# Will this change to a Trainium2 kernel pass its check?

The kernel runs 3 model parts in a row (ditl, santa, persimmon) on the 8 cores of one Trainium2 chip. It is written with Tile and Bass and kept as a source tree under src/, which a build step joins into one file. The check builds it, runs it in the instruction-level simulator with the race detector on, and compares the outputs with a reference. The source before the change passes.

## The change

~~~diff
--- a/src/santa/layer.py
+++ b/src/santa/layer.py
@@ -91,10 +91,8 @@
         ffn.up(env, m, 1, 3, env.b_up)
         env.stream.pause()
         out.add_bias(env, m, 0, 4)
-def down(env, cc, slot, g, nb, i, between=None, then=None):
+def down(env, cc, slot, g, nb, i, between=None):
     part, = ffn.down(env, env.santa, g, nb, i, between)
-    if then:
-        then(env)
     owners(cc, slot, getattr(env.santa, f"z{nb}"), part)
     env.stream.sent(part)
 def owners(cc, slot, z, part):
@@ -125,7 +123,7 @@
     ready = []
     def total(slot, g, nbs, b, stats=None):
         return lambda s: ready.extend(sends(env, slot, g, nbs, ffn.add_up(env, m, s, g, nbs, b, stats)))
-    with tc.collective(replica_groups=ALL, shared_outs=[c.hp[:], c.hs[:], c.xr[:], env.y1[1][:, :, :, :], m.z0[:]], sems=8) as cc:
+    with tc.collective(replica_groups=ALL, shared_outs=[c.hp[:], c.hs[:], c.xr[:], env.y1[1][:, :, :, :]], sems=8) as cc:
         ffn.up(env, m, 0, 1, env.b_up, {1: total((2, 6), 1, (1, 3), 7, c.work)})
         stream.pause()
         ditl.store(env, 5)
@@ -133,8 +131,8 @@
         ffn.up(env, m, 0, 2, env.b_up, {0: persimmon.level(env), 1: persimmon.norm(env)})
         stream.pause()
         persimmon.share(env, cc, 0, 7)
+        persimmon.share_rows(env, cc, 4)
         exchange.to_core_0(env, cc, *env.later, *ready)
-        persimmon.share_rows(env, cc, 4)
         ffn.up(env, m, 0, 3, env.b_up)
         stream.pause()
         stream.behind(c.h, c.hp)
@@ -142,12 +140,15 @@
         persimmon.load_output(env)
         store(env, 1, 0)
         store(env, 1, 2)
-        down(env, cc, 3, 0, 0, 0, persimmon.project(env), persimmon.rotate)
+        part, = ffn.down(env, m, 0, 0, 0, persimmon.project(env))
+        persimmon.rotate(env)
+    landing = [m.z0[:], m.z1[:], m.z2[:], m.z3a[:], m.z3b[:], c.mixes[:], c.ys[:], env.y1[0][:, :, :, :]]
+    with tc.collective(replica_groups=ALL, shared_outs=landing, sems=12) as cc:
+        ready.clear()
+        owners(cc, 3, m.z0, part)
+        stream.sent(part)
         store(env, 1, 1)
         store(env, 1, 3)
-    landing = [m.z1[:], m.z2[:], m.z3a[:], m.z3b[:], c.mixes[:], c.ys[:], env.y1[0][:, :, :, :]]
-    with tc.collective(replica_groups=ALL, shared_outs=landing, sems=11) as cc:
-        ready.clear()
         def steps(*fs):
             def f(s, t):
                 for g in fs:
@@ -158,11 +159,12 @@
             ready.clear()
         down(env, cc, 0, 0, 2, 1, persimmon.score(env))
         persimmon.base(env)
-        down(env, cc, 1, 0, 1, 2, steps({2: total((4, 5), 0, (0, 2), 4)}, persimmon.weigh(env)))
-        send()
+        down(env, cc, 1, 0, 1, 2, persimmon.weigh(env))
+        ffn.down(env, m, 0, 3, 3, steps(persimmon.collect(env), {0: total((4, 5), 0, (0, 2), 4), 2: total((6,), 0, (1,), 5)}), last=True)
+        early, ready[:] = ready[:2], ready[2:]
+        exchange.to_core_0(env, cc, *early)
         for nb in (0, 2):
             store(env, 0, nb)
-        ffn.down(env, m, 0, 3, 3, steps(persimmon.collect(env), {2: total((6,), 0, (1,), 5)}), last=True)
         owners(cc, 2, m.z3a, m.part03a)
         persimmon.mix(env, cc, 3)
         owners(cc, 8, m.z3b, m.part03b)
~~~

## Review

The diff moves the z0 scatter (owners), stream.sent(part) and two stores from the first to the second collective of block_0 in src/santa/layer.py. Which slots do total and sends name before the change?

~~~text
$ cat -n src/santa/layer.py | sed -n '60,139p'
60	            env.nc.tensor.wait_ge(s.dve.sem, s.dve.n)
61	            one.turn(s, gains)
62	            s.free(s.dve, *env.arena.banks(0))
63	            s.free(s.act, m.cols, *env.arena.banks(2))
64	            rest.free_own(s)
65	        exchange.gather(cc, 2, m.h2s1a[:], m.h21a[:], "R p k i -> S p R k i")
66	        exchange.settle(env, m.h21a)
67	        exchange.gather(cc, 5, m.h2s1b[:], m.h21b[:], "R p k i -> S p R k i")
68	        out.products(env, rest, 6, 1, (4, 5, 6, 7))
69	        persimmon.coefficients(env)
70	        persimmon.turn_keys(env, range(4), 0, (0, 1))
71	        out.add_bias(env, m, 1, 2, hold_pool=True)
72	        for i in range(4):
73	            give(cc, 0, m, 0, i)
74	        env.stream.behind(*(getattr(m, f"po0{n}") for n in range(4)))
75	        weights.down(env, range(1, 4))
76	        warm.up(env, 8, 7, 0)
77	        ffn.up_first(env, m, env.b_up)
78	        env.stream.pause()
79	        out.sums(env, m, 0, 0, x, 0)
80	        ditl.finish(env, cc, 4)
81	        with section(env, "b_ln2b", 1) as s:
82	            out.add(env, m, s, 0, 1, x)
83	            two.spread(s)
84	        ffn.up(env, m, 1, 2, env.b_up, {1: two.level})
85	        env.stream.pause()
86	        with section(env, "b_ln2c", 1) as s:
87	            two.turn(s, gains)
88	            s.free(s.dve, m.cols, *env.arena.banks(0))
89	            s.free(s.act, m.cols, *env.arena.banks(2))
90	        exchange.gather(cc, 3, m.h2s0[:], m.h20[:], "R p k i -> S p R k i")
91	        ffn.up(env, m, 1, 3, env.b_up)
92	        env.stream.pause()
93	        out.add_bias(env, m, 0, 4)
94	def down(env, cc, slot, g, nb, i, between=None, then=None):
95	    part, = ffn.down(env, env.santa, g, nb, i, between)
96	    if then:
97	        then(env)
98	    owners(cc, slot, getattr(env.santa, f"z{nb}"), part)
99	    env.stream.sent(part)
100	def owners(cc, slot, z, part):
101	    exchange.scatter(cc, slot, z[:], part[:], "R (S i) t f -> S (R i) t f", i=16)
102	def add_up(env, slots, g, nbs, which, b, go=False):
103	    with section(env, f"b_sum{g}{nbs[0]}", which) as s:
104	        return sends(env, slots, g, nbs, ffn.add_up(env, env.santa, s, g, nbs, b, env.persimmon.work if g else None, go))
105	def sends(env, slots, g, nbs, ys):
106	    return [(slot, [env.y1[g][nb][r] for r in range(8)], y, env.y1[g][nb]) for slot, nb, y in zip(slots, nbs, ys)]
107	def store(env, g, nb, rows=slice(0, 48)):
108	    cols = slice(nb * 512, (nb + 1) * 512)
109	    with exchange.on_core_0(env):
110	        env.nc.sync.dma_start(out=env.outs[1][384 * g : 384 * g + 384, cols].rearrange("(r i) f -> r i f", i=48)[:, rows], in_=env.y1[g][nb][:, rows])
111	def block_1(env):
112	    tc, m, stream = env.tc, env.santa, env.stream
113	    with tc.collective(replica_groups=ALL, shared_outs=[m.z0[:], m.z1[:], m.z2[:], m.z3[:]], sems=4) as cc:
114	        for i, nb in enumerate(out.ORDER):
115	            down(env, cc, i, 1, nb, i)
116	            ditl.store(env, i)
117	            if i:
118	                persimmon.load_projection(env, i - 1)
119	        ffn.up(env, m, 0, 0, env.b_up)
120	        stream.pause()
121	        ditl.store(env, 4)
122	        env.later += add_up(env, (1, 5), 1, (0, 2), 1, 6)
123	def block_0(env):
124	    tc, m, c, stream = env.tc, env.santa, env.persimmon, env.stream
125	    ready = []
126	    def total(slot, g, nbs, b, stats=None):
127	        return lambda s: ready.extend(sends(env, slot, g, nbs, ffn.add_up(env, m, s, g, nbs, b, stats)))
128	    with tc.collective(replica_groups=ALL, shared_outs=[c.hp[:], c.hs[:], c.xr[:], env.y1[1][:, :, :, :], m.z0[:]], sems=8) as cc:
129	        ffn.up(env, m, 0, 1, env.b_up, {1: total((2, 6), 1, (1, 3), 7, c.work)})
130	        stream.pause()
131	        ditl.store(env, 5)
132	        persimmon.load_values(env, (0,))
133	        ffn.up(env, m, 0, 2, env.b_up, {0: persimmon.level(env), 1: persimmon.norm(env)})
134	        stream.pause()
135	        persimmon.share(env, cc, 0, 7)
136	        exchange.to_core_0(env, cc, *env.later, *ready)
137	        persimmon.share_rows(env, cc, 4)
138	        ffn.up(env, m, 0, 3, env.b_up)
139	        stream.pause()
~~~

The first collective of block_0 uses slots 1, 5, 2, 6 for the sends into y1[1], and 0, 7, 4 for share and share_rows. Which slots does the rest of block_0 use?

~~~text
$ cat -n src/santa/layer.py | sed -n '140,205p'
140	        stream.behind(c.h, c.hp)
141	        persimmon.load_values(env, (1, 2))
142	        persimmon.load_output(env)
143	        store(env, 1, 0)
144	        store(env, 1, 2)
145	        down(env, cc, 3, 0, 0, 0, persimmon.project(env), persimmon.rotate)
146	        store(env, 1, 1)
147	        store(env, 1, 3)
148	    landing = [m.z1[:], m.z2[:], m.z3a[:], m.z3b[:], c.mixes[:], c.ys[:], env.y1[0][:, :, :, :]]
149	    with tc.collective(replica_groups=ALL, shared_outs=landing, sems=11) as cc:
150	        ready.clear()
151	        def steps(*fs):
152	            def f(s, t):
153	                for g in fs:
154	                    g(s, t) if callable(g) else g.get(t, lambda s: None)(s)
155	            return f
156	        def send():
157	            exchange.to_core_0(env, cc, *ready)
158	            ready.clear()
159	        down(env, cc, 0, 0, 2, 1, persimmon.score(env))
160	        persimmon.base(env)
161	        down(env, cc, 1, 0, 1, 2, steps({2: total((4, 5), 0, (0, 2), 4)}, persimmon.weigh(env)))
162	        send()
163	        for nb in (0, 2):
164	            store(env, 0, nb)
165	        ffn.down(env, m, 0, 3, 3, steps(persimmon.collect(env), {2: total((6,), 0, (1,), 5)}), last=True)
166	        owners(cc, 2, m.z3a, m.part03a)
167	        persimmon.mix(env, cc, 3)
168	        owners(cc, 8, m.z3b, m.part03b)
169	        warm.up(env, 8, 2, 0)
170	        first, second = slice(0, 32), slice(32, 48)
171	        total_last(env, ready, 9, (0, 1), m.z3a, m.yo3, first, 4)
172	        send()
173	        ready.append(persimmon.output(env, 7))
174	        total_last(env, ready, 10, (2,), m.z3b, m.yo2, second, 5)
175	        send()
176	        store(env, 0, 1)
177	        store(env, 0, 3, first)
178	        stream.close()
179	        persimmon.finish(env)
180	        store(env, 0, 3, second)
181	def total_last(env, ready, slot, ts, z, y, rows, b):
182	    with section(env, f"b_last{b}", b % 2) as s:
183	        y = ffn.add_up_last(env, env.santa, s, ts, z, y, b)
184	    ready.append((slot, [env.y1[0][3][r][rows] for r in range(8)], y, env.y1[0][3][:, rows]))
~~~

The block_0 hunk reaches exchange.scatter (through owners), to_core_0 and on_core_0 (through store), whose bodies are not yet seen. Which semaphores and waits does each of them use?

~~~text
$ cat -n src/common/exchange.py | sed -n '1,80p'
1	from contextlib import contextmanager
2	from concourse import mybir
3	from concourse.replica_groups import get_cc_xor_peer_info
4	from src.common.types import CORES
5	class Due:
6	    total = {}
7	def _land(cc, slot, inc, wait, acquire, sources=()):
8	    key = (id(cc), slot)
9	    Due.total[key] = Due.total.get(key, 0) + inc
10	    if wait:
11	        cc.wait_inc(cc.sems[slot], Due.total.pop(key), acquire=acquire if isinstance(acquire, list) else [acquire], acquire_for_writing=list(sources))
12	def gather(cc, slot, dst, src, pattern, wait=True, acquire=None):
13	    inc = cc.remote_dma_broadcast_einops(dst, src, remote_sem=cc.sems[slot], repeat=pattern)
14	    _land(cc, slot, inc, wait, dst if acquire is None else acquire)
15	def scatter(cc, slot, dst, src, pattern, wait=True, acquire=None, **sizes):
16	    inc = cc.remote_dma_broadcast_einops(dst, src, remote_sem=cc.sems[slot], rearrange=pattern, sizes=sizes or None)
17	    _land(cc, slot, inc, wait, dst if acquire is None else acquire)
18	def settle(env, source):
19	    pool = env.nc.gpsimd
20	    with env.tc.tile_critical(name="settle", done={(env.settled, 1): [source[:]]}):
21	        pool.clobber_nop([pool.lower_ap(source[:])])
22	        pool.nop().then_inc(env.settled, 1)
23	def to_core_0(env, cc, *sends):
24	    for arm in env.tc.SwitchCoreId([mybir.EngineType.Pool], n=128):
25	        rank = arm.logical % CORES
26	        peers = [get_cc_xor_peer_info(arm.logical - rank + r, r, node_id_4=arm.node_id_4) for r in range(CORES)]
27	        to = peers[rank]
28	        for slot, dst, src, whole in sends:
29	            cc.remote_dma(dst[rank], src, remote_sem=cc.sems[slot], pid=to.peer_pid, routing_id=to.peer_routing_id, dma_engine_mask=to.peer_dma_mask)
30	            if rank == 0:
31	                cc.wait_inc(cc.sems[slot], sum(p.peer_dma_mask.bit_count() for p in peers), acquire=[whole])
32	def to_partner(env, cc, slot, dst, src):
33	    for arm in env.tc.SwitchCoreId([mybir.EngineType.Pool], n=128):
34	        to = get_cc_xor_peer_info(arm.logical, 1, node_id_4=arm.node_id_4)
35	        cc.remote_dma(dst, src, remote_sem=cc.sems[slot], pid=to.peer_pid, routing_id=to.peer_routing_id, dma_engine_mask=to.peer_dma_mask)
36	        cc.wait_inc(cc.sems[slot], to.peer_dma_mask.bit_count(), acquire=[dst])
37	def from_core_7(env, cc, slot, dst, src):
38	    for arm in env.tc.SwitchCoreId([mybir.EngineType.Pool], n=128):
39	        rank = arm.logical % CORES
40	        peers = [get_cc_xor_peer_info(arm.logical - rank + 7, 7 ^ r, node_id_4=arm.node_id_4) for r in range(CORES)]
41	        far = peers[0].peer_dma_mask
42	        for r, to in enumerate(peers if rank == 7 else ()):
43	            mask = far if to.peer_dma_mask == far else to.peer_dma_mask ^ far
44	            cc.remote_dma(dst, src(r), remote_sem=cc.sems[slot], pid=to.peer_pid, routing_id=to.peer_routing_id, dma_engine_mask=mask)
45	        cc.wait_inc(cc.sems[slot], far.bit_count(), acquire=[dst])
46	@contextmanager
47	def on_core_0(env):
48	    with env.tc.If(env.pid == 0):
49	        yield
~~~

In exchange.py lines 7 to 17 a gather or scatter whose wait stays True declares one counted wait on cc.sems[slot], and the changed code puts z0 on slot 3 of the collective where persimmon.mix(env, cc, 3) also names 3. Where are cc and slots used in src/persimmon/layer.py?

~~~text
$ grep -rnE 'cc, |cc\.|^def |sems=|slot' src/persimmon/layer.py
4:def load(env):
7:def coefficients(env):
12:def turn_keys(env, ns, which, banks=(6, 7, 4, 5)):
14:def load_projection(env, i):
16:def load_values(env, js):
18:def load_output(env):
20:def level(env):
23:def norm(env):
25:def share(env, cc, slot, slot2):
27:    exchange.scatter(cc, slot, m.hp[:], m.h[:].rearrange("p k t -> p (k t)"), "R (S i) f -> S (R i) f", i=16)
28:    exchange.gather(cc, slot2, m.hs[:].rearrange("p k t -> p (k t)"), m.hp[112:128, :], "R i f -> S (R i) f")
29:def share_rows(env, cc, slot):
31:    exchange.from_core_7(env, cc, slot, m.xr[:], lambda r: ys[r // 2 % 2][64 * (r // 4) : 64 * (r // 4) + 48, (r % 2) * 256 : (r % 2 + 1) * 256])
32:def base(env):
34:def project(env):
36:def rotate(env):
38:def score(env):
52:def weigh(env):
61:def collect(env):
71:def mix(env, cc, slot):
72:    exchange.gather(cc, slot, env.persimmon.mixes[:], env.persimmon.mix[:], "R p k t -> S p R k t")
73:def output(env, slot):
76:    return slot, [m.ys[:, r, :] for r in range(8)], m.y[:], m.ys[:]
77:def finish(env):
~~~

The lines show that persimmon/layer.py 71 to 72 gathers mixes on its slot, so z0 and mixes would share cc.sems[3] in the second collective. Where does the library define wait_inc?

~~~text
$ grep -rnE 'def (wait_inc|remote_dma\b|remote_dma_broadcast_einops|collective)|class .*[Cc]ollective|shared_outs' lib/concourse
(library or docs, not printed)
~~~

Where are ffn.down and add_up defined in src/?

~~~text
$ grep -rnE 'def (down|add_up|add_up_last|up|sent|behind|pause|close|section)\b|\bz0\b|env\.later|yo[0-9]|part0|\bBANKS|def banks' src
src/ditl/layer.py:28:    landing = [m.z0[:], m.z1[:], m.xs0[:], m.xs1[:], m.mixes[:], m.h2p[:], m.ffp[:]]
src/ditl/layer.py:38:    exchange.gather(cc, 0, m.z0[:], m.part0[:], "R i f -> S R (i f)")
src/ditl/plan.py:16:    "part0": ([16, 128], BF16, A + 9 * KB + 288),
src/ditl/plan.py:48:    "z0": ([8, 2048], BF16, A + 84 * KB),
src/ditl/mod.py:21:    rows = (m.part0, m.part1)[part]
src/ditl/mod.py:36:            last = nc.tensor.matmul(ps[:, 8 * h + k : 8 * h + k + 1], m.z0[:, 1024 * h + k : 1024 * h + 1024 : 8], c.ones[0:8, 0:1], start=True, stop=True)
src/ditl/weights.py:12:def up(env, js):
src/ditl/weights.py:16:def down(env, js):
src/ditl/ffn.py:10:def up(env, m, partner):
src/ditl/ffn.py:48:def down(env, m):
src/ditl/qkv.py:40:        s.free(s.pe, w, m.z0, m.sh, m.b3, c.ones, *a.banks(6))
src/common/warm.py:11:def up(env, n, bank, which=0):
src/common/section.py:6:    def up(self, inst, by=1):
src/common/section.py:18:def section(env, name, which=0):
src/common/arena.py:25:    def banks(self, *which):
src/common/stream.py:12:    def behind(self, *sources):
src/common/stream.py:17:    def sent(self, source):
src/common/stream.py:20:    def pause(self):
src/common/stream.py:25:    def close(self):
src/santa/layer.py:94:def down(env, cc, slot, g, nb, i, between=None, then=None):
src/santa/layer.py:102:def add_up(env, slots, g, nbs, which, b, go=False):
src/santa/layer.py:113:    with tc.collective(replica_groups=ALL, shared_outs=[m.z0[:], m.z1[:], m.z2[:], m.z3[:]], sems=4) as cc:
src/santa/layer.py:122:        env.later += add_up(env, (1, 5), 1, (0, 2), 1, 6)
src/santa/layer.py:128:    with tc.collective(replica_groups=ALL, shared_outs=[c.hp[:], c.hs[:], c.xr[:], env.y1[1][:, :, :, :], m.z0[:]], sems=8) as cc:
src/santa/layer.py:136:        exchange.to_core_0(env, cc, *env.later, *ready)
src/santa/layer.py:166:        owners(cc, 2, m.z3a, m.part03a)
src/santa/layer.py:168:        owners(cc, 8, m.z3b, m.part03b)
src/santa/layer.py:171:        total_last(env, ready, 9, (0, 1), m.z3a, m.yo3, first, 4)
src/santa/layer.py:174:        total_last(env, ready, 10, (2,), m.z3b, m.yo2, second, 5)
src/santa/plan.py:51:    **{f"part0{i}": ([128, 3, 512], BF16, A + (52 + 3 * i) * KB) for i in range(3)},
src/santa/plan.py:53:    **{f"{n}{ab}": ([128, 2 - i, 512], BF16, A + (at + 2 * i) * KB) for n, at in (("part03", 61), ("z3", 73)) for i, ab in enumerate("ab")},
src/santa/weights.py:8:def up(env, js):
src/santa/weights.py:11:def down(env, js):
src/santa/ffn.py:35:def up(env, m, g, part, bias, steps={}):
src/santa/ffn.py:53:def down(env, m, g, nb, i, between=None, last=False):
src/santa/ffn.py:55:    parts = [m.part03a, m.part03b] if last else [getattr(m, f"part{g}{nb % (4, 3)[g]}")]
src/santa/ffn.py:60:            part, at = (m.part03b, 0) if last and t == 2 else (parts[0], t)
src/santa/ffn.py:76:def add_up(env, m, s, g, nbs, b, stats=None, go=False):
src/santa/ffn.py:98:def add_up_last(env, m, s, ts, z, y, b):
~~~

The grep pointed to concourse/tile.py line 727 for wait_inc, and src/santa/ffn.py 53 to 98 for down and add_up. What does wait_inc do, which decides the two users of slot 3?

~~~text
$ cat -n lib/concourse/tile.py | sed -n '694,773p'
(library or docs, not printed)
~~~

Apart from slot 3, what do ffn.down and add_up in src/santa/ffn.py allocate, and when is the step for tile 0 called against the banks that add_up uses?

~~~text
$ cat -n src/santa/ffn.py | sed -n '50,118p'
50	        env.stream.go(nc.tensor)
51	        s.free(s.pe, *tokens(m, g), *w_up(env))
52	        s.free(s.act, getattr(m, f"hid{g}{part}"), m.cols)
53	def down(env, m, g, nb, i, between=None, last=False):
54	    nc, a, hids = env.nc, env.arena, [getattr(m, f"hid{g}{i}") for i in range(4)]
55	    parts = [m.part03a, m.part03b] if last else [getattr(m, f"part{g}{nb % (4, 3)[g]}")]
56	    ws = [env.stream.get(f"b_down{j}") for j in range(4)]
57	    with section(env, f"b_down{g}{nb}", i % 2) as s:
58	        groups = Groups(env, s, (6, 7) if i % 2 == 0 else (7, 6))
59	        for t in range(3):
60	            part, at = (m.part03b, 0) if last and t == 2 else (parts[0], t)
61	            def matmuls(bank):
62	                for k in range(cfg.HID):
63	                    last = nc.tensor.matmul(bank, hids[k // 2][:, k % 2, t * 128 : (t + 1) * 128], ws[k // 2][:, k % 2, nb * 512 : (nb + 1) * 512], start=k == 0, stop=k == cfg.HID - 1)
64	                    if between and k == 3:
65	                        between(s, t - 0.5)
66	                return last
67	            groups.run(matmuls, (nc.scalar, s.act, lambda bank: [nc.scalar.copy(part[:, at, :], bank)]))
68	            s.free(s.act, a.psum[groups.banks[t % 2]])
69	            if at == part.shape[1] - 1:
70	                s.free(s.act, part)
71	            if between:
72	                between(s, t)
73	        env.stream.go(nc.tensor)
74	        s.free(s.pe, *hids, *ws)
75	    return parts
76	def add_up(env, m, s, g, nbs, b, stats=None, go=False):
77	    nc, a, pair = env.nc, env.arena, nbs[0] % 2
78	    fold, ps, cols = env.consts.fold[:].rearrange("p t f -> p (t f)"), a.bank(b), slice(512 * pair, 512 * pair + 512)
79	    zs, y, x1 = [getattr(m, f"z{nb}") for nb in nbs], (m.ya, m.yb)[pair] if g else getattr(m, f"yo{nbs[0]}"), (m.x10, m.x11)[g]
80	    rows = slice(0, 128) if len(nbs) == 2 else slice(64 * (nbs[0] // 2), 64 * (nbs[0] // 2) + 64)
81	    for t in range(3):
82	        f = fold[:, 48 * t : min(48 * t + 64, 144)]
83	        for nb, z in zip(nbs, zs):
84	            at = 64 * (nb // 2)
85	            last = nc.tensor.matmul(ps[at : at + f.shape[1]], f, z[:, t, :], start=t == 0, stop=t == 2, skip_group_check=True)
86	    if go:
87	        env.stream.go(nc.tensor)
88	    nc.vector.wait_ge(s.pe.sem, s.pe.up(last))
89	    n = s.dve.up(nc.vector.tensor_tensor(out=y[rows], in0=ps[rows], in1=x1[rows, cols], op=ADD))
90	    s.free(s.dve, *a.banks(b))
91	    if stats is not None:
92	        nc.vector.wait_ge(s.dve.sem, n)
93	        s.dve.up(nc.vector.bn_stats(out=stats[rows, 6 * pair : 6 * pair + 6], in_=y[rows]))
94	        s.free(s.dve, stats)
95	    s.free(s.pe, *zs, env.consts.fold)
96	    s.free(s.dve, y, x1)
97	    return [y[64 * (nb // 2) : 64 * (nb // 2) + 48] for nb in nbs]
98	def add_up_last(env, m, s, ts, z, y, b):
99	    nc, ps, fold, cols = env.nc, env.arena.bank(b), env.consts.fold[:].rearrange("p t f -> p (t f)"), slice(512, 1024)
100	    for j, t in enumerate(ts):
101	        f = fold[:, 48 * t : min(48 * t + 64, 144)]
102	        last = nc.tensor.matmul(ps[64 : 64 + f.shape[1]], f, z[:, j, :], start=j == 0, stop=j == len(ts) - 1, skip_group_check=True)
103	    rows = slice(64 + 16 * ts[0], 80 + 16 * ts[-1])
104	    nc.vector.wait_ge(s.pe.sem, s.pe.up(last))
105	    s.dve.up(nc.vector.tensor_tensor(out=y[rows], in0=ps[rows], in1=m.x10[rows, cols], op=ADD))
106	    s.free(s.pe, z, env.consts.fold)
107	    s.free(s.dve, y, m.x10, *env.arena.banks(b))
108	    return y[rows]
~~~

By tile.py 727 to 773 a wait_inc on a semaphore that is not a kept one, without block_collective, executes nothing itself, and whatever this core afterwards reads from or writes to the acquire buffers waits for the arrivals. So z0's readers wait for a count on slot 3. Which lines in the library state the rule for a second transfer on one slot?

~~~text
$ grep -rnE 'slot.*(reus|again|twice|second|same|distinct|one wait|unused)|(reus|again|twice|second|same|distinct|one wait|unused).*slot|settled_slots|cumulative.*(inc|sem|slot)' lib/concourse/tile.py
(library or docs, not printed)
~~~

layer.py's grep pointed to score, weigh and collect at lines 38 to 71 of src/persimmon/layer.py. On which data does mix depend?

~~~text
$ cat -n src/persimmon/layer.py | sed -n '25,84p'
25	def share(env, cc, slot, slot2):
26	    m = env.persimmon
27	    exchange.scatter(cc, slot, m.hp[:], m.h[:].rearrange("p k t -> p (k t)"), "R (S i) f -> S (R i) f", i=16)
28	    exchange.gather(cc, slot2, m.hs[:].rearrange("p k t -> p (k t)"), m.hp[112:128, :], "R i f -> S (R i) f")
29	def share_rows(env, cc, slot):
30	    m, ys = env.persimmon, (env.santa.ya, env.santa.yb)
31	    exchange.from_core_7(env, cc, slot, m.xr[:], lambda r: ys[r // 2 % 2][64 * (r // 4) : 64 * (r // 4) + 48, (r % 2) * 256 : (r % 2 + 1) * 256])
32	def base(env):
33	    out.base(env, env.persimmon)
34	def project(env):
35	    return lambda s, t: proj.run(env, env.persimmon, s) if t == 0 else None
36	def rotate(env):
37	    turns.run(env, env.persimmon)
38	def score(env):
39	    m, placed = env.persimmon, []
40	    def step(s, t):
41	        if t == 0.5:
42	            placed.append(turns.place(env, m, s))
43	            s.free(s.act, m.qm)
44	        if t == 1:
45	            placed.pop()()
46	            for j in range(3):
47	                scores.part(env, m, s, j)
48	            scores.free(env, m, s, 0, 2)
49	            env.nc.vector.wait_ge(s.dve.sem, s.dve.n)
50	            softmax.maxima(env, m, s)
51	    return step
52	def weigh(env):
53	    m, spread = env.persimmon, []
54	    def step(s, t):
55	        if t == 0:
56	            softmax.exponents(env, m, s)
57	            spread.append(softmax.spread(env, m, s))
58	        if t == 1.5:
59	            values.sums(env, m, s, spread.pop())
60	    return step
61	def collect(env):
62	    m = env.persimmon
63	    def step(s, t):
64	        if t in (-0.5, 0, 0.5):
65	            values.part(env, m, s, int(2 * t) + 1)
66	        if t == 0.5:
67	            values.weighted(env, m, s)
68	        if t == 1:
69	            values.mixes(env, m, s)
70	    return step
71	def mix(env, cc, slot):
72	    exchange.gather(cc, slot, env.persimmon.mixes[:], env.persimmon.mix[:], "R p k t -> S p R k t")
73	def output(env, slot):
74	    m = env.persimmon
75	    out.run(env, m)
76	    return slot, [m.ys[:, r, :] for r in range(8)], m.y[:], m.ys[:]
77	def finish(env):
78	    with exchange.on_core_0(env):
79	        env.nc.sync.dma_start(out=env.outs[2][:, :], in_=env.persimmon.ys[:].rearrange("p r f -> p (r f)"))
~~~

The grep pointed to tile.py line 2362, by which the count of one slot does not show whether a rise is one peer's second transfer or another peer's first. persimmon/layer.py 61 to 72 shows no wait on other cores' z0 before mix. What does the rule there demand for two transfers on one slot?

~~~text
$ cat -n lib/concourse/tile.py | sed -n '2335,2400p'
(library or docs, not printed)
~~~

tile.py 2361 to 2363 asks for a slot of its own for each separately awaited set, which z0 and mixes on slot 3 break. The bank question is not shown by the layer's lines: which banks do the values steps take beside bank 4 of the moved total?

~~~text
$ grep -rnE 'bank|free\(|def ' src/persimmon/values.py
2:def sums(env, m, s, ready):
5:    ps, turned = a.bank(2), a.bank(3).bitcast(BF16)[0:64, 0:192]
19:    s.free(s.pe, m.v, m.px, c.ident, c.ones)
20:    s.free(s.dve, m.rec, m.vp, *a.banks(2))
21:def part(env, m, s, j):
22:    nc, o, v = env.nc, env.arena.bank(1), env.stream.get(f"c_v{j}")
28:    s.free(s.pe, v, m.px, env.arena.psum[1])
29:def weighted(env, m, s):
30:    nc, o = env.nc, env.arena.bank(1)
37:    s.free(s.dve, m.rec, m.vp, m.u, *env.arena.banks(0))
39:def mixes(env, m, s):
40:    nc, c, out = env.nc, env.consts, env.arena.bank(0)[:, 0:96]
48:    s.free(s.pe, m.u, c.stack)
49:    s.free(s.act, m.mix, *env.arena.banks(0))
~~~

values.py names banks 0 to 3 and no bank 4, so the moved total meets no named bank there; softmax and score banks were not shown. Does the count on slot 3 of the second collective mix z0 with mixes?

## Verdict

1. The change moves the z0 scatter into the second collective with slot 3, and adds one slot. persimmon.mix(env, cc, 3) still sends mixes on slot 3 there.
2. Before, z0 used slot 3 of the first collective and mixes slot 3 of the second.
3. Now exchange.py 7 to 17 announces both by wait_inc on the same cc.sems[3]. By tile.py 727 to 754 such a call, on a semaphore that is not kept and without block_collective, executes nothing itself; later accesses to the acquired buffer wait for the count. Tile.py 2361 to 2363 asks for one slot per separately awaited set.
4. The z0 reader is the matmul of ffn.add_up (ffn.py 81 to 85), run from step 0 of the last ffn.down. A core's mixes follow its own z0 read, since values.mixes comes at step 1, but nothing read makes them follow another core's. A fast core's mixes can raise slot 3 of a slow core while a third core's z0 is still out, so the z0 wait can be met by the wrong increments. This weighs most.
5. PSUM: the moved total takes bank 4; ffn.down uses 6 and 7, values.py names 0 to 3. No clash in these lines; the section's event order and the stream's order stay open, weighed as less likely.
6. share_rows now precedes to_core_0 on distinct slots (4 against 1, 5, 2, 6). Its queue order stays open.
7. Outcome: semaphore race on slot 3, likely.

Forecast: semaphore race.

## The check

~~~text
tile_stack_ditl_santa_persimmon.py: 50 modules, 2149 lines
E   concourse.bass_interp.WorkerRaceCondition: Worker process crashed during simulation: 1 (exit code 1), 2 (exit code 1), 3 (exit code 1), 4 (exit code 1), 5 (exit code 1), 6 (exit code 1), 7 (exit code 1), 8 (exit code 1)
E   Worker 1 raised bass_rust.SemaphoreRace: core 2 (I-6269) increments semaphore 143:collective_9_88 from 18 to 20 and is ordered neither after PE (I-16276)'s wait for it >= 16 nor after core 0 (I-5532) (incremented it to 2), core 1 (I-5532) (incremented it to 4), core 6 (I-5532) (incremented it to 6), core 4 (I-5532) (incremented it to 8), core 7 (I-5532) (incremented it to 10), core 2 (I-5532) (incremented it to 12), core 3 (I-5532) (incremented it to 14), core 5 (I-5532) (incremented it to 16), which that wait counted: on hardware it may land first and be what that wait saw instead.
E   (The other workers' errors are in this exception's `raised`, and on stderr.)
1 failed
~~~

## Finding the cause

The run ended in a semaphore race: on worker 1 an increment from 18 to 20 is not ordered after a PE wait for 16. Which slots does the changed second collective take, and which of its 12 is free?

~~~text
$ grep -rnE 'sems=|owners\(|down\(env, cc|total\(|total_last\(|output\(env|mix\(env|share|cc, [0-9]+' src/santa/layer.py
25:    with tc.collective(replica_groups=ALL, shared_outs=landing, sems=5) as cc:
28:        exchange.gather(cc, 0, m.xs1[:], m.xt1[:], "R p k i -> S p R k i")
33:        exchange.gather(cc, 1, m.kvs[:], m.kv[:], "R p k t -> S p R k t")
35:        exchange.gather(cc, 2, m.xs0[:], m.xt0[:], "R p k i -> S p R k i")
46:            give(cc, 3, m, 1, i)
52:    with tc.collective(replica_groups=ALL, shared_outs=landing, sems=6) as cc:
65:        exchange.gather(cc, 2, m.h2s1a[:], m.h21a[:], "R p k i -> S p R k i")
67:        exchange.gather(cc, 5, m.h2s1b[:], m.h21b[:], "R p k i -> S p R k i")
73:            give(cc, 0, m, 0, i)
80:        ditl.finish(env, cc, 4)
90:        exchange.gather(cc, 3, m.h2s0[:], m.h20[:], "R p k i -> S p R k i")
94:def down(env, cc, slot, g, nb, i, between=None):
96:    owners(cc, slot, getattr(env.santa, f"z{nb}"), part)
98:def owners(cc, slot, z, part):
111:    with tc.collective(replica_groups=ALL, shared_outs=[m.z0[:], m.z1[:], m.z2[:], m.z3[:]], sems=4) as cc:
113:            down(env, cc, i, 1, nb, i)
124:    def total(slot, g, nbs, b, stats=None):
126:    with tc.collective(replica_groups=ALL, shared_outs=[c.hp[:], c.hs[:], c.xr[:], env.y1[1][:, :, :, :]], sems=8) as cc:
127:        ffn.up(env, m, 0, 1, env.b_up, {1: total((2, 6), 1, (1, 3), 7, c.work)})
133:        persimmon.share(env, cc, 0, 7)
134:        persimmon.share_rows(env, cc, 4)
140:        persimmon.load_output(env)
146:    with tc.collective(replica_groups=ALL, shared_outs=landing, sems=12) as cc:
148:        owners(cc, 3, m.z0, part)
160:        down(env, cc, 0, 0, 2, 1, persimmon.score(env))
162:        down(env, cc, 1, 0, 1, 2, persimmon.weigh(env))
163:        ffn.down(env, m, 0, 3, 3, steps(persimmon.collect(env), {0: total((4, 5), 0, (0, 2), 4), 2: total((6,), 0, (1,), 5)}), last=True)
168:        owners(cc, 2, m.z3a, m.part03a)
169:        persimmon.mix(env, cc, 3)
170:        owners(cc, 8, m.z3b, m.part03b)
173:        total_last(env, ready, 9, (0, 1), m.z3a, m.yo3, first, 4)
175:        ready.append(persimmon.output(env, 7))
176:        total_last(env, ready, 10, (2,), m.z3b, m.yo2, second, 5)
183:def total_last(env, ready, slot, ts, z, y, rows, b):
~~~

The second collective, opened at line 146 with 12 sems, names slots 0 to 2, 3 twice (lines 148 and 169), 4 to 7, 8, 9 and 10; slot 11 is free. Does giving z0 slot 11 end the race?

The message says that, on worker 1, core 2's I-6269 raises collective_9_88 from 18 to 20, while the PE wait I-16276 for 16 counted eight increments of 2 by I-5532, one per core. In src/santa/layer.py line 148 scatters z0 on slot 3, and line 169 gathers mixes on slot 3 of the same collective. Likely I-5532 is the z0 scatter and I-6269 the mixes gather. A core sends mixes once its own work is done, which does not show that worker 1 has all of z0, so its PE wait could be met by mixes in place of a late z0 send. The change set this off by moving the z0 scatter out of the first collective while keeping its slot number.

~~~diff
--- a/src/santa/layer.py
+++ b/src/santa/layer.py
@@ -145,7 +145,7 @@
     landing = [m.z0[:], m.z1[:], m.z2[:], m.z3a[:], m.z3b[:], c.mixes[:], c.ys[:], env.y1[0][:, :, :, :]]
     with tc.collective(replica_groups=ALL, shared_outs=landing, sems=12) as cc:
         ready.clear()
-        owners(cc, 3, m.z0, part)
+        owners(cc, 11, m.z0, part)
         stream.sent(part)
         store(env, 1, 1)
         store(env, 1, 3)
~~~

With z0 on slot 11, each of the two sets has its own semaphore, so this race likely disappears. The sems=12 of line 146 already provides the slot. The check likely passes; the order of share_rows before to_core_0 and the moved total remain not fully followed.

~~~text
tile_stack_ditl_santa_persimmon.py: 50 modules, 2149 lines
Relative error of output 0 in the simulator: 2.430e-03
Relative error of output 1 in the simulator: 4.882e-03
Relative error of output 2 in the simulator: 5.131e-03
1 passed
~~~

## Why

The change moved the z0 scatter in src/santa/layer.py into the second collective of block_0 and kept slot 3, which persimmon.mix names there for the mixes gather, so both sets used one semaphore. The first run stopped with SemaphoreRace on worker 1: core 2's increment of collective_9_88 from 18 to 20 was ordered neither after PE's wait for 16 nor after the eight increments that it counted. That these eight were z0's and the later one came from mixes is likely, not printed. Giving z0 slot 11, the patch's one edit, made the check pass, which bears out the shared slot as the cause. In these runs z0 and mixes on one slot of one collective failed, while slot 3 of separate collectives, or slots 11 and 3 of one, held.

Read before the verdict: src/santa/layer.py:60-139, src/santa/layer.py:140-205, src/common/exchange.py:1-80, lib/concourse/tile.py:694-773, src/santa/ffn.py:50-118, src/persimmon/layer.py:25-84, lib/concourse/tile.py:2335-2400.
